# Will this change to a Trainium2 kernel pass its check?

The kernel runs 3 model parts in a row (ditl, santa, persimmon) on the 8 cores of one Trainium2 chip. It is written with Tile and Bass and kept as a source tree under src/, which a build step joins into one file. The check builds it, runs it in the instruction-level simulator with the race detector on, and compares the outputs with a reference. The source before the change passes.

## The change

~~~diff
--- a/src/ditl/layer.py
+++ b/src/ditl/layer.py
@@ -10,6 +10,7 @@
     for i, (p, n, rows) in enumerate(tokens.own_rows(env.ins["ditl_x"], env.pid)):
         (nc.sync, nc.scalar)[i % 2].dma_start(out=m.x[p : p + n, :], in_=rows)
     weights.q(env)
+    weights.k(env, (0,))
 def vectors(env):
     pack = columns.Pack(env.ditl.rows)
     for name in ("b_mod", "b_q", "b_k", "b_up"):
@@ -34,7 +35,7 @@
         pack.out(nc, m.bmod[:], "b_mod", "b_up")
         qkv.prepare(env, m)
         env.stream.hold()
-        weights.k(env)
+        weights.k(env, (1,))
         weights.v(env)
         weights.mod(env, 1)
         mod.columns(env, m, 0, 1)
@@ -61,13 +62,15 @@
         attention.run(env, m)
         for g, mix in enumerate((m.mix0, m.mix1)):
             exchange.scatter(cc, 5, m.mixes[:, :, g, :], mix[:], "R p (S i) -> S p R i", wait=g == 1, acquire=m.mixes[:])
+        warm.up(env, 6, 7)
         mod.columns(env, m, 1, 1)
         mod.gate(env, m, 0, 0)
-        warm.up(env, 2, 7)
+        warm.up(env, 4, 7)
 def feed_forward_half(env, load_next):
     m = env.ditl
     out.run(env, m)
     mod.gate(env, m, 1, 0)
+    warm.up(env, 5, 7)
     out.norm_second(env, m)
     env.stream.hold()
     santa_weights.projections(env)
--- a/src/ditl/weights.py
+++ b/src/ditl/weights.py
@@ -7,8 +7,8 @@
         env.stream.load(f"a_{name}{j}", [128, 4, 1024], lambda t, j=j: [(t[:], tiled(env.ins[f"ditl_w_{name}"], 4 * j, 4))], slot=slots[j])
 def q(env, js=None):
     rows(env, "q", (2, 3), js)
-def k(env):
-    rows(env, "k", (4, 5))
+def k(env, js=None):
+    rows(env, "k", (4, 5), js)
 def v(env):
     rows(env, "v", (6, 7))
 def out(env):
--- a/src/santa/ffn.py
+++ b/src/santa/ffn.py
@@ -2,7 +2,7 @@
 from src.common.section import section
 from src.common.types import ACT, ADD
 from src.santa import config as cfg
-def up(env, m, g, part, bias):
+def up(env, m, g, part, bias, hold_pool=False):
     nc, a, h2s, hid = env.nc, env.arena, (m.h2s0, m.h2s1)[g], (m.hid0, m.hid1)[g]
     ws = [env.stream.get(f"b_up{j}") for j in range(4)]
     with section(env, f"b_up{g}{part}", part % 2) as s:
@@ -17,6 +17,8 @@
             groups.run(matmuls, (nc.scalar, s.act, gelu))
             if g == 1 and n == 0:
                 env.stream.go(nc.tensor)
+            if hold_pool and n == 0:
+                nc.gpsimd.wait_ge(s.pe.sem, s.pe.n)
             s.free(s.pe, a.psum[4 + n % 2])
             s.free(s.act, a.psum[4 + n % 2])
         s.free(s.pe, h2s, *ws)
--- a/src/santa/layer.py
+++ b/src/santa/layer.py
@@ -38,18 +38,17 @@
         attention.run(env, m)
         for g, mix in ((1, m.mix1), (0, m.mix0)):
             exchange.scatter(cc, 3, m.mixes[:, :, :, 64 * g : 64 * g + 48], mix[:], "R p h (S i) -> S p R h i", wait=g == 0, acquire=m.mixes[:])
-    warm.up(env, 8, 3)
+    warm.up(env, 20, 3)
     at = {name: env.pack_b.at[name][0] for name in env.pack_b.at}
-    with tc.collective(replica_groups=ALL, shared_outs=[env.y0_all[:, :, :], m.h2s0[:], m.h2s1[:]], sems=3) as cc:
-        ditl.finish(env, cc, 2)
+    with tc.collective(replica_groups=ALL, shared_outs=[env.y0_all[:, :, :], m.h2s1[:]], sems=2) as cc:
+        ditl.finish(env, cc, 1)
         out.run(env, m, x, (at["g_m"], at["b_m"]))
         exchange.gather(cc, 0, m.h2s1[:], m.h2[:, 1], "R p k i -> S p R k i")
-        exchange.gather(cc, 1, m.h2s0[:], m.h2[:, 0], "R p k i -> S p R k i")
     env.b_up = at["b_up"]
     out.add_bias(env, m)
     for j in range(3):
         persimmon.turn_keys(env, j)
-    warm.up(env, 6, 7)
+    warm.up(env, 14, 7)
 def down(env, cc, slot, g, nb):
     m = env.santa
     part = ffn.down(env, m, g, nb)
@@ -65,9 +64,12 @@
     tc, m = env.tc, env.santa
     env.stream.hold()
     weights.down(env)
-    with tc.collective(replica_groups=ALL, shared_outs=[m.z0[:], m.z1[:], m.z2[:], m.z3[:], env.y1[1][0:2]], sems=6) as cc:
+    landing = [m.h2s0[:], m.z0[:], m.z1[:], m.z2[:], m.z3[:], env.y1[1][0:2]]
+    with tc.collective(replica_groups=ALL, shared_outs=landing, sems=7) as cc:
         for part in range(4):
-            ffn.up(env, m, 1, part, env.b_up)
+            ffn.up(env, m, 1, part, env.b_up, hold_pool=part == 0)
+            if part == 0:
+                exchange.gather(cc, 6, m.h2s0[:], m.h2[:, 0], "R p k i -> S p R k i")
             if part == 1:
                 ditl.store(env)
                 persimmon.load_late(env)
--- a/src/santa/ln.py
+++ b/src/santa/ln.py
@@ -16,6 +16,7 @@
             eng.wait_ge(s.pe.sem, n)
             src = halves(a.bank(lo // 4).bitcast(BF16)[:, 0:512].rearrange("p (k t) -> p k t", k=4))
             up.up(copy(m.xt[:, :, lo : lo + 4, :], src))
+        nc.scalar.preload_act_table(ACT.Exp)
         s.free(s.dve, x, m.xn, m.work, m.xt, c.minus_half, *a.banks(0))
         s.free(s.act, m.xt, *a.banks(0))
         s.free(s.pe, c.ident, m.xn, *a.banks(0))
~~~

## Review

Nothing has been read yet beyond the diff, which moves the h2s0 gather in src/santa/layer.py from the collective that holds ditl.finish to the feed-forward collective. What do the full lines of src/santa/layer.py show about the order of gathers, warm-ups and collectives around that move?

~~~text
$ cat -n src/santa/layer.py | sed -n '1,80p'
1	from src.common import exchange, warm
2	from src.common.types import ALL
3	from src.ditl import layer as ditl
4	from src.persimmon import layer as persimmon
5	from src.persimmon import weights as persimmon_weights
6	from src.santa import attention, ffn, fold, ln, out, plan, qkv, weights
7	def load(env):
8	    env.santa = env.arena.table("b", plan.TABLE)
9	    env.pack_b = fold.load(env, env.santa)
10	    env.nc.vector.memset(env.santa.mixes[:], 0.0)
11	def early(env):
12	    nc, m = env.nc, env.santa
13	    env.pack_b.turn(nc, env.arena.bank(3), env.consts.ident)
14	    fold.bias(env, m)
15	    weights.out(env, range(4))
16	def attention_half(env):
17	    tc, m, x = env.tc, env.santa, env.ditl.y
18	    warm.up(env, 6, 7)
19	    ln.first(env, m, x)
20	    env.pack_b.out(env.nc, m.cols[:], "b_q", "b_m")
21	    fold.bias_out(env, m)
22	    with tc.collective(replica_groups=ALL, shared_outs=[m.xs0[:], m.xs1[:], m.kvs[:], m.mixes[:]], sems=4) as cc:
23	        exchange.gather(cc, 0, m.xs1[:], m.xt[:, 1], "R p k i -> S p R k i")
24	        qkv.keys_values(env, m)
25	        exchange.gather(cc, 2, m.kvs[:], m.kv[:], "R p k t -> S p R k t")
26	        exchange.gather(cc, 1, m.xs0[:], m.xt[:, 0], "R p k i -> S p R k i")
27	        env.stream.hold()
28	        weights.out(env, range(4, 8))
29	        weights.up(env, (0, 1))
30	        out.load(env, m)
31	        persimmon.load(env)
32	        env.stream.hold()
33	        weights.up(env, (2, 3))
34	        persimmon_weights.keys(env)
35	        warm.up(env, 12, 3)
36	        qkv.queries(env, m)
37	        qkv.order(env, m)
38	        attention.run(env, m)
39	        for g, mix in ((1, m.mix1), (0, m.mix0)):
40	            exchange.scatter(cc, 3, m.mixes[:, :, :, 64 * g : 64 * g + 48], mix[:], "R p h (S i) -> S p R h i", wait=g == 0, acquire=m.mixes[:])
41	    warm.up(env, 8, 3)
42	    at = {name: env.pack_b.at[name][0] for name in env.pack_b.at}
43	    with tc.collective(replica_groups=ALL, shared_outs=[env.y0_all[:, :, :], m.h2s0[:], m.h2s1[:]], sems=3) as cc:
44	        ditl.finish(env, cc, 2)
45	        out.run(env, m, x, (at["g_m"], at["b_m"]))
46	        exchange.gather(cc, 0, m.h2s1[:], m.h2[:, 1], "R p k i -> S p R k i")
47	        exchange.gather(cc, 1, m.h2s0[:], m.h2[:, 0], "R p k i -> S p R k i")
48	    env.b_up = at["b_up"]
49	    out.add_bias(env, m)
50	    for j in range(3):
51	        persimmon.turn_keys(env, j)
52	    warm.up(env, 6, 7)
53	def down(env, cc, slot, g, nb):
54	    m = env.santa
55	    part = ffn.down(env, m, g, nb)
56	    exchange.scatter(cc, slot, getattr(m, f"z{nb}")[:], part[:], "R (S i) t f -> S (R i) t f", i=16)
57	def add_up(env, cc, slot, g, nb, which):
58	    m = env.santa
59	    y = ffn.add_up(env, m, g, nb, which, env.persimmon.work if g else None)
60	    exchange.gather(cc, slot, env.y1[g][nb], y, "R p f -> S R p f")
61	def store(env, g, nb):
62	    cols = slice(nb * 512, (nb + 1) * 512)
63	    env.nc.sync.dma_start(out=env.outs[1][384 * g : 384 * g + 384, cols].rearrange("(r i) f -> r i f", i=48), in_=env.y1[g][nb])
64	def block_1(env):
65	    tc, m = env.tc, env.santa
66	    env.stream.hold()
67	    weights.down(env)
68	    with tc.collective(replica_groups=ALL, shared_outs=[m.z0[:], m.z1[:], m.z2[:], m.z3[:], env.y1[1][0:2]], sems=6) as cc:
69	        for part in range(4):
70	            ffn.up(env, m, 1, part, env.b_up)
71	            if part == 1:
72	                ditl.store(env)
73	                persimmon.load_late(env)
74	        for nb in range(4):
75	            down(env, cc, nb, 1, nb)
76	            if nb > 1:
77	                add_up(env, cc, 2 + nb, 1, nb - 2, nb % 2)
78	def block_0(env):
79	    tc, m, c = env.tc, env.santa, env.persimmon
80	    with tc.collective(replica_groups=ALL, shared_outs=[c.hs[:], env.y1[1][2:4], m.z0[:], m.z1[:]], sems=5) as cc:
~~~

The lines show h2s0 gathered at line 47, in the collective opened at line 43, and block_1's collective at line 68 with slots 0 to 5 used. What does the rest of src/santa/layer.py show about block_0's use of h2s0 and of the slots, and about what follows block_1?

~~~text
$ cat -n src/santa/layer.py | sed -n '78,130p'
78	def block_0(env):
79	    tc, m, c = env.tc, env.santa, env.persimmon
80	    with tc.collective(replica_groups=ALL, shared_outs=[c.hs[:], env.y1[1][2:4], m.z0[:], m.z1[:]], sems=5) as cc:
81	        ffn.up(env, m, 0, 0, env.b_up)
82	        add_up(env, cc, 1, 1, 2, 1)
83	        add_up(env, cc, 2, 1, 3, 0)
84	        ffn.up(env, m, 0, 1, env.b_up)
85	        persimmon.norm(env)
86	        persimmon.share(env, cc, 0)
87	        store(env, 1, 0)
88	        store(env, 1, 1)
89	        ffn.up(env, m, 0, 2, env.b_up)
90	        ffn.up(env, m, 0, 3, env.b_up)
91	        store(env, 1, 2)
92	        store(env, 1, 3)
93	        persimmon.project(env)
94	        persimmon.rotate(env)
95	        down(env, cc, 3, 0, 0)
96	        down(env, cc, 4, 0, 1)
97	        persimmon.score(env)
98	    with tc.collective(replica_groups=ALL, shared_outs=[c.mixes[:], c.ys[:], m.z2[:], m.z3[:], env.y1[0][:, :, :, :]], sems=8) as cc:
99	        down(env, cc, 2, 0, 2)
100	        persimmon.weigh(env)
101	        persimmon.mix(env, cc, 0)
102	        add_up(env, cc, 4, 0, 0, 0)
103	        down(env, cc, 3, 0, 3)
104	        add_up(env, cc, 5, 0, 1, 1)
105	        store(env, 0, 0)
106	        persimmon.output(env, cc, 1)
107	        add_up(env, cc, 6, 0, 2, 0)
108	        store(env, 0, 1)
109	        add_up(env, cc, 7, 0, 3, 1)
110	        persimmon.finish(env)
111	        store(env, 0, 2)
112	        store(env, 0, 3)
~~~

Those lines show that block_0 starts with ffn.up(env, m, 0, 0) at line 81, which the diff says reads h2s0, after a collective that would now receive h2s0. They left open where h2 and h2s0 lie in SBUF. What does src/santa/plan.py show of the offsets of h2, h2s0, h2s1 and the tiles whose bytes they share?

~~~text
$ cat -n src/santa/plan.py | sed -n '1,80p'
1	from src.common.types import BF16, F32, KB
2	A = 4 * KB
3	T = A + 196 * KB
4	TABLE = {
5	    "wf": ([128, 8, 512], BF16, A + 44 * KB),
6	    "ga": ([128, 2, 2, 8], BF16, A + 58 * KB + 512),
7	    "ga32": ([128, 2, 2, 8], F32, A + 58 * KB + 576),
8	    "fold": ([128, 2, 256], F32, A + 59 * KB),
9	    "rows": ([44, 128], BF16, A + 96 * KB),
10	    "cols": ([128, 44], F32, T + 6688),
11	    "bias": ([128, 4], F32, T + 6880),
12	    "work": ([128, 64], F32, A + 8 * KB),
13	    "brow": ([128, 1024], BF16, A + 67 * KB),
14	    "xn": ([128, 1024], BF16, A + 6 * KB),
15	    "xt": ([128, 2, 8, 48], BF16, A + 40 * KB),
16	    "xs0": ([128, 8, 8, 48], BF16, A + 12 * KB),
17	    "xs1": ([128, 8, 8, 48], BF16, A + 18 * KB),
18	    "kv": ([128, 2, 96], BF16, A + 42 * KB),
19	    "kvs": ([128, 8, 2, 96], BF16, A + 24 * KB),
20	    "q": ([128, 2, 768], BF16, A + 28 * KB),
21	    "kt": ([128, 768], BF16, A + 31 * KB),
22	    "vt": ([128, 768], BF16, A + 32 * KB + 512),
23	    "v": ([128, 6, 128], BF16, A + 34 * KB),
24	    "mixes": ([128, 8, 2, 128], BF16, A + 36 * KB),
25	    "p": ([128, 3, 768], BF16, A + 44 * KB),
26	    "pt": ([128, 2, 768], BF16, A + 49 * KB),
27	    "mixq": ([128, 2, 128], BF16, A + 52 * KB),
28	    "nm": ([128, 12], F32, A + 52 * KB + 512),
29	    "sums": ([128, 12], F32, A + 52 * KB + 576),
30	    "rec": ([128, 12], F32, A + 52 * KB + 640),
31	    "mix0": ([128, 2, 384], BF16, A + 64 * KB),
32	    "mix1": ([128, 2, 384], BF16, A + 65 * KB + 512),
33	    "x1": ([128, 2048], F32, A + 12 * KB),
34	    "xn2": ([128, 2048], BF16, A + 20 * KB),
35	    "h2": ([128, 2, 16, 48], BF16, A + 24 * KB),
36	    "h2s1": ([128, 8, 16, 48], BF16, A + 40 * KB),
37	    "h2s0": ([128, 8, 16, 48], BF16, A + 52 * KB),
38	    "hid0": ([128, 8, 384], BF16, A + 28 * KB),
39	    "hid1": ([128, 8, 384], BF16, A + 34 * KB),
40	    "part0": ([128, 3, 512], BF16, A + 20 * KB),
41	    "part1": ([128, 3, 512], BF16, A + 23 * KB),
42	    "part2": ([128, 3, 512], BF16, A),
43	    **{f"z{i}": ([128, 3, 512], BF16, A + (64 + 3 * i) * KB) for i in range(4)},
44	    **{f"y{i}": ([128, 512], BF16, A + (4 + i) * KB) for i in range(4)},
45	}
~~~

The plan puts h2 at A+24 KB beside part1 at A+23 KB, and h2s0 at A+52 KB. Hazards: part1 over h2, landing bytes of h2s0, semaphore counts, and gpsimd order. What do src/santa/ffn.py lines show of engines and parts?

~~~text
$ cat -n src/santa/ffn.py | sed -n '1,70p'
1	from src.common.groups import Groups
2	from src.common.section import section
3	from src.common.types import ACT, ADD
4	from src.santa import config as cfg
5	def up(env, m, g, part, bias):
6	    nc, a, h2s, hid = env.nc, env.arena, (m.h2s0, m.h2s1)[g], (m.hid0, m.hid1)[g]
7	    ws = [env.stream.get(f"b_up{j}") for j in range(4)]
8	    with section(env, f"b_up{g}{part}", part % 2) as s:
9	        groups = Groups(env, s, (4, 5))
10	        for n in (2 * part, 2 * part + 1):
11	            def matmuls(bank):
12	                for k in range(cfg.KT):
13	                    last = nc.tensor.matmul(bank[:, 0:384], ws[k // 4][:, k % 4, n * 128 : (n + 1) * 128], h2s[:, :, k, :], start=k == 0, stop=k == cfg.KT - 1)
14	                return last
15	            out = hid[:, n, :].rearrange("p (t s i) -> p s t i", t=3, s=8)
16	            gelu = lambda bank: [nc.scalar.activation(out, bank[:, 0:384].rearrange("p (s t i) -> p s t i", s=8, t=3), ACT.Gelu_apprx_tanh, bias=m.cols[:, bias + n : bias + n + 1])]
17	            groups.run(matmuls, (nc.scalar, s.act, gelu))
18	            if g == 1 and n == 0:
19	                env.stream.go(nc.tensor)
20	            s.free(s.pe, a.psum[4 + n % 2])
21	            s.free(s.act, a.psum[4 + n % 2])
22	        s.free(s.pe, h2s, *ws)
23	        s.free(s.act, hid, m.cols)
24	def down(env, m, g, nb):
25	    nc, a, hid = env.nc, env.arena, (m.hid0, m.hid1)[g]
26	    part = (m.part0, m.part1, m.part2, m.part0)[nb] if g else (m.part0, m.part1)[nb % 2]
27	    ws = [env.stream.get(f"b_down{j}") for j in range(4)]
28	    with section(env, f"b_down{g}{nb}", nb % 2) as s:
29	        groups = Groups(env, s, (6, 7) if nb % 2 == 0 else (7, 6))
30	        for t in range(3):
31	            def matmuls(bank):
32	                for k in range(cfg.HID):
33	                    last = nc.tensor.matmul(bank, hid[:, k, t * 128 : (t + 1) * 128], ws[k // 2][:, k % 2, nb * 512 : (nb + 1) * 512], start=k == 0, stop=k == cfg.HID - 1)
34	                return last
35	            groups.run(matmuls, (nc.scalar, s.act, lambda bank: [nc.scalar.copy(part[:, t, :], bank)]))
36	            s.free(s.pe, a.psum[groups.banks[t % 2]])
37	            s.free(s.act, a.psum[groups.banks[t % 2]])
38	        s.free(s.pe, hid, *ws)
39	        s.free(s.act, part)
40	    return part
41	def add_up(env, m, g, nb, which, stats=None):
42	    nc, a, fold, rows = env.nc, env.arena, env.consts.fold, slice(64 * g, 64 * g + 48)
43	    z, ps, cols = getattr(m, f"z{nb}"), env.arena.bank(4 + nb % 2), slice(nb * 512, (nb + 1) * 512)
44	    y = getattr(m, f"y{nb}")
45	    with section(env, f"b_sum{g}{nb}", which) as s:
46	        for t in range(3):
47	            last = nc.tensor.matmul(ps[rows], fold[:, t, :], z[:, t, :], start=t == 0, stop=t == 2)
48	        nc.vector.wait_ge(s.pe.sem, s.pe.up(last))
49	        n = s.dve.up(nc.vector.tensor_tensor(out=y[rows], in0=ps[rows], in1=m.x1[rows, cols], op=ADD))
50	        if stats is not None:
51	            nc.vector.wait_ge(s.dve.sem, n)
52	            s.dve.up(nc.vector.bn_stats(out=stats[rows, 6 * nb : 6 * nb + 6], in_=y[rows]))
53	            s.free(s.dve, stats)
54	        s.free(s.pe, z, fold, *a.banks(4 + nb % 2))
55	        s.free(s.dve, y, m.x1, *a.banks(4 + nb % 2))
56	    return y[rows]
~~~

The offsets are known, while the waits inside the moved gather are not. What does src/common/exchange.py show about the engine, acquire, wait and semaphore of gather and scatter?

~~~text
$ cat -n src/common/exchange.py | sed -n '1,70p'
1	from src.common.types import ADD
2	class Due:
3	    total = {}
4	def _land(cc, slot, inc, wait, acquire, sources=()):
5	    key = (id(cc), slot)
6	    Due.total[key] = Due.total.get(key, 0) + inc
7	    if wait:
8	        cc.wait_inc(cc.sems[slot], Due.total.pop(key), acquire=[acquire], acquire_for_writing=list(sources))
9	def gather(cc, slot, dst, src, pattern, wait=True, acquire=None):
10	    inc = cc.remote_dma_broadcast_einops(dst, src, remote_sem=cc.sems[slot], repeat=pattern)
11	    _land(cc, slot, inc, wait, dst if acquire is None else acquire)
12	def scatter(cc, slot, dst, src, pattern, wait=True, acquire=None, **sizes):
13	    inc = cc.remote_dma_broadcast_einops(dst, src, remote_sem=cc.sems[slot], rearrange=pattern, sizes=sizes or None)
14	    _land(cc, slot, inc, wait, dst if acquire is None else acquire)
15	def reduce(cc, slot, dst, src, pattern, **sizes):
16	    inc = cc.remote_dma_broadcast_einops(dst, src, remote_sem=cc.sems[slot], reduce=pattern, op=ADD, sizes=sizes or None)
17	    _land(cc, slot, inc, True, dst, [src])
~~~

The change reads s.pe.sem and s.pe.n within a section and waits on them from gpsimd. What does src/common/section.py show about which semaphores a section uses, when they are cleared and who waits for them?

~~~text
$ cat -n src/common/section.py | sed -n '1,80p'
1	from contextlib import contextmanager
2	ENGINES = ("pe", "act", "dve", "pool", "sp")
3	class Count:
4	    def __init__(self, sem):
5	        self.sem, self.n = sem, 0
6	    def up(self, inst, by=1):
7	        inst.then_inc(self.sem, by)
8	        self.n += by
9	        return self.n
10	class Section:
11	    def __init__(self, sems, done):
12	        self.done = done
13	        for name, sem in zip(ENGINES, sems):
14	            setattr(self, name, Count(sem))
15	    def free(self, count, *tensors, at=None):
16	        self.done.setdefault((count.sem, count.n if at is None else at), []).extend(t[:] for t in tensors)
17	@contextmanager
18	def section(env, name, which=0):
19	    done = {}
20	    s = Section(env.sems[which], done)
21	    with env.tc.tile_critical(name=name, done=done):
22	        yield s
23	        for e in ENGINES:
24	            c = getattr(s, e)
25	            if c.n:
26	                done.setdefault((c.sem, c.n), [])
~~~

The lines show that section counts come from env.sems[which] and that gather passes no source to acquire_for_writing. h2 at A+24 to A+27 KB overlaps part1. Where does lib/ define the collective, its broadcast, its wait_inc and its critical section?

~~~text
$ grep -rnE 'def (collective|tile_critical|remote_dma_broadcast\w*|wait_inc|preload_act_table|wait_ge|__exit__|__enter__)\b|acquire_for_writing|shared_outs' lib/concourse
(library or docs, not printed)
~~~

The stub lib/concourse/tile_rust.pyi line 849 defines tile_critical, as the grep pointed out. Which lines of that stub name the collective class, its wait_inc and its release of the send source?

~~~text
$ grep -rnE 'collective|Collective|wait_inc|remote_dma|acquire|local_sem' lib/concourse/tile_rust.pyi
(library or docs, not printed)
~~~

The stub shows a ring of collective semaphores, 8 by default, at lines 483 to 551, and take_collective_slots at line 694. Where in lib/concourse/tile.py do the collective context, its entry barrier, its sems and its wait_inc stand?

~~~text
$ grep -rnE 'class TileCollectiveContext|def |collective_wait_slots|take_collective_slots|REBASE|rebase' lib/concourse/tile.py
(library or docs, not printed)
~~~

The grep pointed to lib/concourse/tile.py line 603 for the collective context. What do lines 603 to 682 of tile.py show about entry, send sources and semaphore reuse?

~~~text
$ cat -n lib/concourse/tile.py | sed -n '603,682p'
(library or docs, not printed)
~~~

The class text starts at line 603 of lib/concourse/tile.py. What do the lines from 683 to 760 show about the count that a collective's semaphore may hold and the order of source overwrites?

~~~text
$ cat -n lib/concourse/tile.py | sed -n '683,762p'
(library or docs, not printed)
~~~

The pe count that the new Pool wait names is set by Groups, whose lines are unread; the wait takes s.pe.n after groups.run for n equal to 0. What does src/common/groups.py show about when that count rises and which reader follows?

~~~text
$ cat -n src/common/groups.py | sed -n '1,40p'
1	class Groups:
2	    def __init__(self, env, s, banks):
3	        self.env, self.s, self.banks, self.at = env, s, banks, 0
4	        self.freed = {b: None for b in banks}
5	    def run(self, matmuls, *outs):
6	        b = self.banks[self.at % len(self.banks)]
7	        self.at += 1
8	        for count, n in self.freed[b] or ():
9	            self.env.nc.tensor.wait_ge(count.sem, n)
10	        bank = self.env.arena.bank(b)
11	        n = self.s.pe.up(matmuls(bank))
12	        self.freed[b] = []
13	        for engine, count, f in outs:
14	            engine.wait_ge(self.s.pe.sem, n)
15	            for inst in f(bank):
16	                count.up(inst)
17	            self.freed[b].append((count, count.n))
18	        return bank
~~~

groups.py line 11 raises s.pe.n with the first matmuls. The late h2s0 gather keeps h2 at A+24 KB alive into block_1 and lands at A+52 KB to A+64 KB. Does the check on the changed kernel agree that it passes?

## Verdict

1. The change moves the h2s0 gather into block_1, behind a Pool wait in the first up section, and adds warm-ups, an earlier a_k0 load and an Exp preload.
2. Pool order: groups.py line 11 raises s.pe.n with the first matmuls, and the wait follows in the same section. Those matmuls read h2s1, whose gather precedes on Pool (layer.py line 46). The likely result is no cycle.
3. Source: part1 (A+23 KB) shares bytes with h2 (A+24 KB), formerly sent one collective earlier. gather sets no local_sem, and tile.py lines 633 to 635 then give the send one of Tile's few DMA-complete semaphores; the write of part1 likely waits.
4. Landing: h2s0, at A+52 KB to A+64 KB, is in the new shared_outs. wait_inc acquires h2s0 before block_0 reads it (line 81).
5. Counts: down and add_up use slots 0 to 5, the gather slot 6, within the ring default of 8.
6. The Pool wait weighs most and comes out safe.

Forecast: passes.

## The check

~~~text
tile_stack_ditl_santa_persimmon.py: 50 modules, 1678 lines
Relative error of output 0 in the simulator: 2.339e-03
Relative error of output 1 in the simulator: 4.617e-03
Relative error of output 2 in the simulator: 4.890e-03
1 passed
~~~

## What the pass rests on

The run passed, so the Pool order closed and the preload did no harm. The acquire of h2s0 in the moved gather now separates arrivals from the read at block_0's first up section. What do lines 762 to 830 of lib/concourse/tile.py show about which other instructions wait for announced arrivals?

~~~text
$ cat -n lib/concourse/tile.py | sed -n '760,832p'
(library or docs, not printed)
~~~

The passed source now holds the changed block_1, and the edit needs its exact lines. What do lines 60 to 85 of src/santa/layer.py show as the gather's text and as the first reads in block_0?

~~~text
$ cat -n src/santa/layer.py | sed -n '60,90p'
60	def store(env, g, nb):
61	    cols = slice(nb * 512, (nb + 1) * 512)
62	    env.nc.sync.dma_start(out=env.outs[1][384 * g : 384 * g + 384, cols].rearrange("(r i) f -> r i f", i=48), in_=env.y1[g][nb])
63	def block_1(env):
64	    tc, m = env.tc, env.santa
65	    env.stream.hold()
66	    weights.down(env)
67	    landing = [m.h2s0[:], m.z0[:], m.z1[:], m.z2[:], m.z3[:], env.y1[1][0:2]]
68	    with tc.collective(replica_groups=ALL, shared_outs=landing, sems=7) as cc:
69	        for part in range(4):
70	            ffn.up(env, m, 1, part, env.b_up, hold_pool=part == 0)
71	            if part == 0:
72	                exchange.gather(cc, 6, m.h2s0[:], m.h2[:, 0], "R p k i -> S p R k i")
73	            if part == 1:
74	                ditl.store(env)
75	                persimmon.load_late(env)
76	        for nb in range(4):
77	            down(env, cc, nb, 1, nb)
78	            if nb > 1:
79	                add_up(env, cc, 2 + nb, 1, nb - 2, nb % 2)
80	def block_0(env):
81	    tc, m, c = env.tc, env.santa, env.persimmon
82	    with tc.collective(replica_groups=ALL, shared_outs=[c.hs[:], env.y1[1][2:4], m.z0[:], m.z1[:]], sems=5) as cc:
83	        ffn.up(env, m, 0, 0, env.b_up)
84	        add_up(env, cc, 1, 1, 2, 1)
85	        add_up(env, cc, 2, 1, 3, 0)
86	        ffn.up(env, m, 0, 1, env.b_up)
87	        persimmon.norm(env)
88	        persimmon.share(env, cc, 0)
89	        store(env, 1, 0)
90	        store(env, 1, 1)
~~~

By the docstring of wait_inc in tile.py, whatever this core reads from or writes to an acquire buffer (one that the peers wrote) after that call waits for the arrivals, as do some further instructions that it lists, and line 72 of src/santa/layer.py holds the gather with its default acquire of h2s0. Naming z3 there instead keeps slot and count. Does block_0's read at line 83 then lose its order after the peers' writes?

The moved gather's wait_inc acquires h2s0, which makes the matmuls of b_up00 on PE wait until slot 6 has its full count. With z3 acquired instead, the slot, the announced count and the send remain, but PE reaches b_up00 with waits for z0 and z1 and none for h2s0. Those come from other slots and prove no landing of h2s0. The bytes have likely arrived by then, after four up and four down parts, so the values may be right while the race detector finds the peers' writes and the PE read unordered.

~~~diff
--- a/src/santa/layer.py
+++ b/src/santa/layer.py
@@ -69,7 +69,7 @@
         for part in range(4):
             ffn.up(env, m, 1, part, env.b_up, hold_pool=part == 0)
             if part == 0:
-                exchange.gather(cc, 6, m.h2s0[:], m.h2[:, 0], "R p k i -> S p R k i")
+                exchange.gather(cc, 6, m.h2s0[:], m.h2[:, 0], "R p k i -> S p R k i", acquire=m.z3[:])
             if part == 1:
                 ditl.store(env)
                 persimmon.load_late(env)
~~~

Data race: the check fails with a RaceCondition on h2s0 between a peer's broadcast write and the PE matmul read in b_up00 of block_0, rather than with a deadlock or wrong values.

~~~text
tile_stack_ditl_santa_persimmon.py: 50 modules, 1678 lines
E   concourse.bass_interp.WorkerRaceCondition: Worker process crashed during simulation: 2 (exit code 1), 4 (exit code 1), 5 (exit code 1), 6 (exit code 1), 7 (exit code 1), 8 (exit code 1)
E   Worker 2 raised bass_rust.RaceCondition: Multi-core race on timed_kernel/b_h2s0_1293: prior op issued by core 2, current op issued by core 1 (detected on core 1)
E   READ(timed_kernel/b_h2s0_1293) without proper synchronization with prior op WRITE(timed_kernel/b_h2s0_1293) that updates collective_2_88 to 50, but this READ only waited on collective_2_88 >= 48.
E   Prior Instruction I-2924 :  PL RemoteDMABroadcastHostgenTriggerAnt wait:S[monotonic_255]>=R[Pool_monotonic_255_cnt] out=[dt.bfloat16@timed_kernel/b_h2s0_1293_set:[[6144, 128], [1, 6144]]] in=[dt.bfloat16@timed_kernel/b_h2_1291_set:[[1536, 128], [1, 768]]] contiguous_bytes=1536 remote_sem=129 remote_sem_name=collective_2_88 local_sem_update=SyncUpdate(sync_type='semaphore', id=138, ant_name='DMAHOSTGEN0_88', update_mode='sem-add-imm', update_value=16, update_reg=None) src_stride_d=0 src_stride_i=262144 src_stride_j=0 dst_stride_s=1536 dst_stride_i=262144 dst_stride_j=0 dim_i=128 dim_j=1 dst_shared=False cce=0 cce_dtype=0 replica_group_size=8 port_peer_only=False  layer=timed_kernel
E   Current Instruction I-3270 :  PE Matmult wait:S[pe0]>=163 out=[dt.float32@bank4_set:[[512, 128], [1, 384]]] in=[dt.bfloat16@timed_kernel/b_h2s0_1293_set:[[6144, 128], [768, 8], [1, 48]], dt.bfloat16@timed_kernel/w_b_up0_1983_set:[[4096, 128], [1, 128]]] start_tensor_calc=True stop_tensor_calc=False tile_size=(128, 128) tile_position=(0, 0)  layer=timed_kernel
E   Prior WRITE AP: PhysicalAccessPattern(ap=[[6144, 128], [1, 768]], offset=1536, dtype=dt.bfloat16, dynamic_ap_info=None, memref='timed_kernel/b_h2s0_1293', memsetref='timed_kernel/b_h2s0_1293_set', shape_register=None, bass_ap=None)
E   Current READ AP: PhysicalAccessPattern(ap=[[6144, 128], [768, 8], [1, 48]], offset=0, dtype=dt.bfloat16, dynamic_ap_info=None, memref='timed_kernel/b_h2s0_1293', memsetref='timed_kernel/b_h2s0_1293_set', shape_register=None, bass_ap=None)
E   Shadow view of prior WRITE:1816
E   Shadow view of current READ:1898
E   Prior Instruction Traceback:
E     File "test_sim_stack_ditl_santa_persimmon.py", line 1161, in test_tile_stack_ditl_santa_persimmon
E       _rtest()
E     File "test_sim_stack_ditl_santa_persimmon.py", line 867, in test_tile_stack_ditl_santa_persimmon
E       _ret = tile_stack_ditl_santa_persimmon_kernel(tc, ins, outs)
E     File "src/main.py:23, in tile_stack_ditl_santa_persimmon_kernel
E       schedule__run(env)
E     File "src/schedule.py:9, in schedule__run
E       santa_layer__block_1(env)
E     File "src/santa/layer.py:72, in santa_layer__block_1
E       common_exchange__gather(cc, 6, m.h2s0[:], m.h2[:, 0], "R p k i -> S p R k i", acquire=m.z3[:])
E     File "src/common/exchange.py:10, in common_exchange__gather
E       inc = cc.remote_dma_broadcast_einops(dst, src, remote_sem=cc.sems[slot], repeat=pattern)
E     File "concourse/tile.py", line 989, in remote_dma_broadcast_einops
E     File "concourse/bass.py", line 830, in remote_dma_broadcast_einops
E   Current Instruction Traceback:
E     File "test_sim_stack_ditl_santa_persimmon.py", line 1161, in test_tile_stack_ditl_santa_persimmon
E       _rtest()
E     File "test_sim_stack_ditl_santa_persimmon.py", line 867, in test_tile_stack_ditl_santa_persimmon
E       _ret = tile_stack_ditl_santa_persimmon_kernel(tc, ins, outs)
E     File "src/main.py:23, in tile_stack_ditl_santa_persimmon_kernel
E       schedule__run(env)
E     File "src/schedule.py:10, in schedule__run
E       santa_layer__block_0(env)
E     File "src/santa/layer.py:83, in santa_layer__block_0
E       santa_ffn__up(env, m, 0, 0, env.b_up)
E     File "src/santa/ffn.py:17, in santa_ffn__up
E       groups.run(matmuls, (nc.scalar, s.act, gelu))
E     File "src/common/groups.py:11, in run
...
E     File "src/santa/ffn.py:13, in matmuls
E       last = nc.tensor.matmul(bank[:, 0:384], ws[k // 4][:, k % 4, n * 128 : (n + 1) * 128], h2s[:, :, k, :], start=k == 0, stop=k == santa_config__KT - 1)
E   caused by RuntimeError: in instruction I-3270: OpDebugInfo(OpDebugInfoData { op_name: None, tensorizer_id: None, filename: Some("tile_stack_ditl_santa_persimmon.py"), lineno: Some(1304), bass_funcname: Some("santa_ffn__up.<locals>.matmuls"), kernel_name: Some("test_tile_stack_ditl_santa_persimmon:timed_kernel"), 
E   (The other workers' errors are in this exception's `raised`, and on stderr.)
1 failed
~~~

## Why

In the changed src/santa/layer.py, block_1 sends h2[:, 0] to h2s0 after the first up section, and gather in src/common/exchange.py by default names h2s0 in the acquire of wait_inc. That version passed. The try put z3 in that acquire and left send, slot and count alone: the race detector raised RaceCondition. Core 1's PE matmul in b_up00 of block_0 read h2s0 having waited for collective_2_88 only up to 48, while core 2's broadcast write raises it to 50. This bears out the acquire; the runs do not isolate the Pool wait, the shared_outs entry, part1's reuse of h2's bytes, the early a_k0 load, the warm-ups or the Exp preload.

In these runs the read of h2s0 held where the gather's wait_inc acquired h2s0, and raced where it acquired z3 instead.

Read before the verdict: src/santa/layer.py:1-80, src/santa/layer.py:78-130, src/santa/plan.py:1-80, src/santa/ffn.py:1-70, src/common/exchange.py:1-70, src/common/section.py:1-80, lib/concourse/tile.py:603-682, lib/concourse/tile.py:683-762, src/common/groups.py:1-40.
